# Will this change to a Trainium2 kernel pass its check?

The kernel runs 3 model parts in a row (fnetl, yuan, dsdec) on the 8 cores of one Trainium2 chip. It is written with Tile and Bass and kept as a source tree under src/, which a build step joins into one file. The check builds it, runs it in the instruction-level simulator with the race detector on, and compares the outputs with a reference. The source before the change passes.

## The change

~~~diff
--- a/src/common/constants.py
+++ b/src/common/constants.py
@@ -1,5 +1,5 @@
 import numpy as np
-from concourse import mybir
+from concourse import bass, mybir
 from src.common.stream import Load
 COPY = mybir.ActivationFunctionType.Copy
 IDENT, TURN_Y, TURN_D, CAUSAL, BLOCKS = 0, 128, 256, 384, 512
@@ -24,6 +24,11 @@
     for b in range(3):
         t[32 * b : 32 * b + 32, BLOCKS + b] = 1.0
     return t
+def own_mask(kit, row):
+    last = np.zeros((8 * 128, 1), np.float32)
+    last[7 * 128 :] = 1.0
+    table = kit.nc.inline_tensor(last, name="last_core")
+    return Load("MASK", kit.arena["MASK"], kit.arena["MASK"][:], table[bass.ds(row, 128), :])
 def vec(kit, name, first=0, count=None):
     at, blocks = VECTORS[name]
     return kit.arena["VECB"][:, at + first : at + first + (blocks if count is None else count)]
--- a/src/common/evacuate.py
+++ b/src/common/evacuate.py
@@ -1,5 +1,5 @@
 from src.common import fold
-def by_receiver(kit, s, blocks, banks, product, *, per_part, tokens):
+def by_receiver(kit, s, blocks, banks, product, *, per_part, tokens, after_part=None):
     nc, a, pe = kit.nc, kit.arena, kit.pe
     left = []
     for m in range(blocks):
@@ -17,4 +17,6 @@
         if m % per_part == per_part - 1:
             s.ends(kit.act, a[f"OUT{m // per_part}"])
             s.ends(kit.dve, a[f"OUT{m // per_part}"])
+            if after_part:
+                after_part(m // per_part)
 
--- a/src/common/exchange.py
+++ b/src/common/exchange.py
@@ -1,34 +1,41 @@
+from typing import NamedTuple
 from concourse import mybir
 from concourse.libnrt import PhysicalAddress, get_dma_mask_from_physical, logical_to_physical_core_id
 CORES = [list(range(8))]
 ARMS = 128
+class Part(NamedTuple):
+    src: object
+    dst: object
+    form: dict
+    slot: object = None
+def gather(src, dst):
+    return Part(src, dst, dict(repeat="R p f -> S p R f"))
+def scatter(src, dst):
+    return Part(src, dst, dict(rearrange="R p S f -> S p R f"))
+def to_root(src, dst, slot):
+    return Part(src, dst, {}, slot)
 class Exchange:
     def __init__(self, tc):
         self.tc = tc
-    def _send(self, parts, root=None, **form):
-        outs = [dst for _, dst in parts] + ([root[1]] if root else [])
+    def send(self, *parts):
+        outs = [part.dst for part in parts]
         with self.tc.collective(replica_groups=CORES, shared_outs=outs, sems=len(outs)) as cc:
-            steps = [
-                cc.remote_dma_broadcast_einops(dst, src, remote_sem=arrived, **form) for (src, dst), arrived in zip(parts, cc.sems)
-            ]
-            if root:
-                self._to_root(cc, cc.sems[len(parts)], *root)
-            for (_, dst), arrived, step in zip(parts, cc.sems, steps):
-                cc.wait_inc(arrived, step, acquire=[dst])
+            waits = []
+            for part, arrived in zip(parts, cc.sems):
+                if part.slot:
+                    self._to_root(cc, arrived, part)
+                else:
+                    waits.append((part, arrived, cc.remote_dma_broadcast_einops(part.dst, part.src, remote_sem=arrived, **part.form)))
+            for part, arrived, step in waits:
+                cc.wait_inc(arrived, step, acquire=[part.dst])
         self.tc.no_sync_barrier()
-    def gather(self, *parts, root=None, pattern="R p f -> S p R f"):
-        self._send(parts, root, repeat=pattern)
-    def scatter(self, *parts, root=None, pattern="R p S f -> S p R f"):
-        self._send(parts, root, rearrange=pattern)
-    def to_root(self, *root):
-        self._send((), root)
-    def _to_root(self, cc, arrived, src, dst, slot):
+    def _to_root(self, cc, arrived, part):
         for arm in self.tc.SwitchCoreId([mybir.EngineType.Pool], n=ARMS):
             rank, root = place_of(arm)
             engines = get_dma_mask_from_physical(int(arm), root.phys)
-            cc.remote_dma(slot(rank), src, remote_sem=arrived, pid=root.pnc, routing_id=root.rid, dma_engine_mask=engines)
+            cc.remote_dma(part.slot(rank), part.src, remote_sem=arrived, pid=root.pnc, routing_id=root.rid, dma_engine_mask=engines)
             if rank == 0:
-                cc.wait_inc(arrived, sum(masks_to_root(arm)), acquire=[dst])
+                cc.wait_inc(arrived, sum(masks_to_root(arm)), acquire=[part.dst])
     def on_root(self, engines):
         for arm in self.tc.SwitchCoreId(engines, n=ARMS):
             if place_of(arm)[0] == 0:
--- a/src/common/plan.py
+++ b/src/common/plan.py
@@ -7,20 +7,18 @@
     "C": 24576,
     "D": 16384,
     "F": 27648,
-    "H": 14336,
+    "H": 12288,
     "OUT": 10240,
     "IN": 10240,
     "W1": 2560,
-    "W2": 2560,
-    "W3": 1280,
-    "W4": 1280,
+    "W2": 6144,
     "W6": 4864,
     "W7": 1280,
     "W8": 1280,
     "W9": 1664,
     "W11": 4096,
     "W12": 768,
-    "W13": 3328,
+    "W13": 2304,
 }
 PLACES = {
     "CB": ("K", 0, (128, 640), bf),
@@ -38,6 +36,7 @@
     "LNR": ("K", 4320, (128, 160), f32),
     "GCR": ("K", 4960, (3, 512), bf),
     "QP": ("K", 5984, (128, 5, 3, 32), bf),
+    "MASK": ("K", 7488, (128, 1), f32),
     "ZERO": ("K", 6976, (128, 256), bf),
     "X": ("A", 0, (128, 5, 1024), bf),
     "CD": ("A", 10240, (128, 8, 1024), bf),
@@ -57,9 +56,9 @@
     "FOLD": ("H", 0, (128, 4, 256), bf),
     "VS": ("W1", 0, (128, 8, 80), f32),
     "CV": ("W2", 0, (128, 8, 80), f32),
-    "SQ": ("W3", 0, (128, 8, 80), bf),
-    "X1B0": ("W4", 0, (128, 4, 80), bf),
-    "X1B1": ("W4", 640, (128, 4, 80), bf),
+    "SQ": ("W2", 2560, (128, 8, 80), bf),
+    "X1B0": ("W2", 3840, (128, 4, 80), bf),
+    "X1B1": ("W2", 4480, (128, 4, 80), bf),
     "VB": ("W7", 0, (128, 8, 80), bf),
     "Y0T": ("W8", 0, (128, 8, 80), bf),
     "Y0G": ("F", 0, (80, 8, 1024), bf),
@@ -85,14 +84,15 @@
     "MIX": ("D", 14336, (128, 2, 320), bf),
     "X2": ("W1", 0, (128, 16, 40), f32),
     "HT": ("W2", 0, (128, 16, 40), f32),
-    "SQ2": ("W3", 0, (128, 16, 40), bf),
-    "H2T0": ("W4", 0, (128, 8, 40), bf),
-    "H2T1": ("W4", 640, (128, 8, 40), bf),
+    "SQ2": ("W2", 2560, (128, 16, 40), bf),
+    "H2T0": ("W2", 3840, (128, 8, 40), bf),
+    "H2T1": ("W2", 4480, (128, 8, 40), bf),
     "HID": ("W6", 0, (128, 6, 320), bf),
     "SG": ("W9", 0, (128, 2, 320), bf),
     "Y1T": ("W8", 0, (128, 16, 40), bf),
     "Y1R": ("W11", 0, (128, 2048), bf),
-    "Y1X": ("W12", 0, (128, 16, 24), bf),
+    "XM": ("W11", 0, (128, 16, 24), bf),
+    "P24": ("W7", 0, (128, 2, 8, 24), bf),
     "WG3": ("A", 0, (128, 16, 684), bf),
     "WU3": ("A", 21888, (128, 16, 684), bf),
     "LATT": ("B", 0, (128, 4, 3, 1024), bf),
@@ -103,22 +103,25 @@
     "ROT": ("F", 24576, (128, 3, 8, 64), bf),
     "WUK": ("H", 0, (128, 4, 256), bf),
     "WUV": ("H", 2048, (128, 4, 256), bf),
-    "WUKT": ("H", 4096, (128, 2, 512), bf),
-    "WO3": ("H", 6144, (128, 2, 2048), bf),
-    "GX": ("IN", 0, (128, 8, 384), bf),
+    "WUKT": ("B", 30720, (128, 2, 512), bf),
+    "WO3": ("H", 4096, (128, 2, 2048), bf),
+    "GX0": ("W2", 0, (128, 8, 192), bf),
+    "GX1": ("W2", 3072, (128, 8, 192), bf),
+    "X3T": ("W12", 0, (128, 16, 24), bf),
     "GO": ("OUT", 0, (128, 8, 384), bf),
     "X4": ("W1", 0, (128, 16, 24), f32),
     "HT3": ("W2", 0, (128, 16, 24), f32),
     "DR": ("W2", 0, (128, 576), f32),
-    "SQ3": ("W3", 0, (128, 16, 24), bf),
-    "H3T": ("W4", 0, (128, 16, 24), bf),
+    "SQ3": ("W2", 2560, (128, 16, 24), bf),
+    "H3T": ("W2", 3840, (128, 16, 24), bf),
     "PR": ("W6", 0, (128, 1040), bf),
     "PRT": ("W6", 2080, (128, 9, 96), bf),
     "CTX": ("W6", 3808, (128, 512), bf),
     "OS": ("W7", 0, (128, 16, 24), bf),
     "Y2T": ("W8", 0, (128, 16, 24), bf),
     "SG3": ("W9", 0, (128, 6, 24), f32),
-    "FS": ("W9", 576, (128, 16, 24), bf),
+    "FS0": ("W9", 576, (128, 8, 24), bf),
+    "FS1": ("W9", 960, (128, 8, 24), bf),
     "HID3": ("W9", 1344, (128, 6, 24), bf),
     "Y2R": ("W11", 0, (128, 2048), bf),
     "QS": ("W13", 0, (128, 8, 36), bf),
@@ -129,6 +132,6 @@
     "MX3": ("W13", 2112, (128, 2, 24), bf),
     "LNT": ("W13", 2208, (128, 5, 3), bf),
     "PD": ("W13", 2240, (128, 3), bf),
-    "LNB": ("W13", 2272, (128, 512), bf),
+    "LNB": ("D", 14592, (128, 512), bf),
 }
 
--- a/src/dsdec/config.py
+++ b/src/dsdec/config.py
@@ -7,7 +7,6 @@
 HID = 5472 // 8
 FT = [(128 * m, min(128, HID - 128 * m)) for m in range(6)]
 SCALE = 0.072168784
-LAST = 7
 ROW = 36
 ALL = ("core_a", "core_b", "hbm")
 SPEC = {
--- /dev/null
+++ b/src/dsdec/stage_enter.py
@@ -0,0 +1,21 @@
+from src.dsdec.config import KD
+def run(kit):
+    nc, a, pe, act, dve = kit.nc, kit.arena, kit.pe, kit.act, kit.dve
+    with kit.section("dsdec_enter") as s:
+        half = KD // 2
+        for part in range(2):
+            total = a.bank(part, 192)
+            for r in range(8):
+                ins = nc.tensor.matmul(total, a["CB"][:, :128], a[f"GX{part}"][:, r, :], start=r == 0, stop=r == 7)
+            line, engine = (act, nc.scalar) if part else (dve, nc.vector)
+            copy = nc.scalar.copy if part else nc.vector.tensor_copy
+            pe.hold(engine, pe.tick(ins))
+            s.ends(pe, a[f"GX{part}"])
+            x = a["X3T"][:, half * part : half * part + half, :]
+            line.tick(copy(x, total.rearrange("p (m t) -> p m t", m=half)))
+            s.ends(line, a["X3T"])
+        kit.stream.feed(20, after=(pe, pe.n))
+        s.last()
+        s.ends(pe, a["CB"])
+        s.ends_all(pe, act, dve)
+
--- a/src/dsdec/stage_ffn.py
+++ b/src/dsdec/stage_ffn.py
@@ -1,15 +1,14 @@
 from concourse import mybir
 from src.common.layout import cols, zero_tail
 from src.dsdec import small_norm
-from src.dsdec.config import B, FT, KD, LAST
+from src.dsdec.config import B, FT, KD
 ACTF, MULT = mybir.ActivationFunctionType, mybir.AluOpType.mult
 def run(kit):
     nc, a, pe, act, dve = kit.nc, kit.arena, kit.pe, kit.act, kit.dve
     with kit.section("dsdec_ffn") as s:
         ident, total = a["CB"][:, :128], a.bank(0, KD * B)
-        pe.tick(nc.tensor.matmul(total, ident, a["GX"][:, LAST, :], start=True, stop=False))
-        s.ends(pe, a["GX"])
-        kit.warm(s, 4, 4)
+        nc.tensor.matmul(total, ident, a["X3T"][:], start=True, stop=False)
+        kit.warm(s, 5, 4)
         dve.tick(zero_tail(nc.vector, a["HID3"]))
         for r in range(8):
             ins = nc.tensor.matmul(total, ident, a["GO"][:, r, :], start=False, stop=r == 7)
@@ -36,16 +35,21 @@
             gated = act.tick(nc.scalar.activation(a["SG3"][rows, m, :], gate[rows, m, :], ACTF.Silu))
             act.hold(nc.vector, gated)
             made = dve.tick(nc.vector.tensor_tensor(a["HID3"][rows, m, :], a["SG3"][rows, m, :], up[rows, m, :], MULT))
+        s.ends(pe, a["H3T"])
         dve.hold(nc.tensor, made)
-        out = a.bank(3, KD * B).rearrange("p (m t) -> p m t", m=KD)
-        for m in range(KD):
-            for k in range(len(FT)):
-                ins = nc.tensor.matmul(out[:, m, :], a["WDN"][:, k, cols(m)], a["HID3"][:, k, :], start=k == 0, stop=k == len(FT) - 1)
-        pe.hold(nc.scalar, pe.tick(ins))
-        act.tick(nc.scalar.copy(a["FS"][:], out))
-        s.ends(act, a["FS"])
+        for part in range(2):
+            out = a.bank(3 + part, KD // 2 * B).rearrange("p (m t) -> p m t", m=KD // 2)
+            for m in range(KD // 2):
+                for k in range(len(FT)):
+                    w = a["WDN"][:, k, cols(KD // 2 * part + m)]
+                    ins = nc.tensor.matmul(out[:, m, :], w, a["HID3"][:, k, :], start=k == 0, stop=k == len(FT) - 1)
+            line, engine = (act, nc.scalar) if part else (dve, nc.vector)
+            copy = nc.scalar.copy if part else nc.vector.tensor_copy
+            pe.hold(engine, pe.tick(ins))
+            line.tick(copy(a[f"FS{part}"][:], out))
+            s.ends(line, a[f"FS{part}"])
         s.last()
-        s.ends(pe, *a.get("GO", "CB", "SQ3", "ONES_B", "H3T", "WG3", "WU3", "HID3", "WDN"))
+        s.ends(pe, *a.get("X3T", "GO", "CB", "SQ3", "ONES_B", "WG3", "WU3", "HID3", "WDN"))
         s.ends(act, *a.get("SQ3", "LNR", "EPS", "SG3"))
         s.ends(dve, *a.get("X4", "HT3", "H3T", "LNR", "VECB", "SG3", "HID3"))
         s.ends_all(pe, act, dve)
--- a/src/dsdec/stage_finish.py
+++ b/src/dsdec/stage_finish.py
@@ -4,15 +4,16 @@
 def run(kit):
     nc, a, pe, act, dve = kit.nc, kit.arena, kit.pe, kit.act, kit.dve
     with kit.section("dsdec_finish") as s:
-        total = a.bank(0, KD * B)
         kit.warm(s, 4, 4)
-        for r in range(8):
-            ins = nc.tensor.matmul(total, a["CB"][:, :128], a["GX"][:, r, :], start=r == 0, stop=r == 7)
-        pe.hold(nc.vector, pe.tick(ins))
-        n = dve.tick(nc.vector.tensor_tensor(a["Y2T"][:], total.rearrange("p (m t) -> p m t", m=KD), a["X4"][:], ADD))
+        for part in range(2):
+            total, m = a.bank(part, 192), slice(KD // 2 * part, KD // 2 * part + KD // 2)
+            for r in range(8):
+                ins = nc.tensor.matmul(total, a["CB"][:, :128], a[f"GX{part}"][:, r, :], start=r == 0, stop=r == 7)
+            pe.hold(nc.vector, pe.tick(ins))
+            n = dve.tick(nc.vector.tensor_tensor(a["Y2T"][:, m, :], total.rearrange("p (m t) -> p m t", m=KD // 2), a["X4"][:, m, :], ADD))
         dve.hold(nc.tensor, n)
         for half in range(2):
-            rows = a.bank(1 + half, 1024, rows=B, dtype=BF)
+            rows = a.bank(2 + half, 1024, rows=B, dtype=BF)
             for j in range(8):
                 ins = nc.tensor.transpose(rows[:, 128 * j : 128 * j + 128], a["Y2T"][:, 8 * half + j, :], a["CB"][:, :128])
             line, engine = (dve, nc.vector) if half else (act, nc.scalar)
@@ -22,7 +23,7 @@
         s.ends(act, a["Y2R"])
         s.ends(dve, a["Y2R"])
         s.last()
-        s.ends(pe, *a.get("GX", "CB", "Y2T"))
+        s.ends(pe, *a.get("GX0", "GX1", "CB", "Y2T"))
         s.ends(dve, *a.get("X4", "Y2T"))
         s.ends_all(pe, act, dve)
 
--- a/src/dsdec/stage_queries.py
+++ b/src/dsdec/stage_queries.py
@@ -1,6 +1,6 @@
 from concourse import mybir
 from src.dsdec import small_norm
-from src.dsdec.config import B, DOWN, KC, KD, LAST, SCALE
+from src.dsdec.config import B, DOWN, KC, KD, SCALE
 ACTF = mybir.ActivationFunctionType
 def contract(kit, out, weights, first, count, moving):
     for k in range(KD):
@@ -11,14 +11,13 @@
 def run(kit):
     nc, a, pe, act, dve = kit.nc, kit.arena, kit.pe, kit.act, kit.dve
     with kit.section("dsdec_queries") as s:
-        x3, h = a["GX"][:, LAST, :].rearrange("p (m t) -> p m t", m=KD), a["H3T"]
+        x3, h = a["X3T"][:], a["H3T"]
         squared = act.tick(nc.scalar.activation(a["SQ3"][:], x3, ACTF.Square))
         dve.hold(nc.tensor, small_norm.run(kit, x3, "dsdec_g_a", a.bank(7, B), squared=squared))
         heads = a.bank(0, 4 * B).rearrange("p (j t) -> p j t", j=4)
         for j, (first, count) in enumerate(((0, 128), (192, 128), (128, 64), (320, 64))):
             ins = contract(kit, heads[:count, j, :], a["WQ3"], first, count, h)
         pe.hold(nc.scalar, pe.tick(ins))
-        kit.stream.feed(20, after=(pe, 1))
         nc.scalar.copy(a["QB"][:, 0:2, :], heads[:, 0:2, :])
         raw = act.tick(nc.scalar.copy(a["QB"][:64, 2:4, :], heads[:64, 2:4, :]))
         down = a.bank(1, B, rows=DOWN)
@@ -44,7 +43,7 @@
         s.ends(dve, a["QS"])
         s.last()
         s.ends(pe, *a.get("SQ3", "ONES_B", "H3T", "WQ3", "WKV", "WUKT", "QB", "M3"))
-        s.ends(act, *a.get("GX", "SQ3", "LNR", "EPS", "QB"))
-        s.ends(dve, *a.get("GX", "HT3", "H3T", "LNR", "VECB"))
+        s.ends(act, *a.get("X3T", "SQ3", "LNR", "EPS", "QB"))
+        s.ends(dve, *a.get("X3T", "HT3", "H3T", "LNR", "VECB"))
         s.ends_all(pe, act, dve)
 
--- a/src/fnetl/stage_rows.py
+++ b/src/fnetl/stage_rows.py
@@ -5,11 +5,12 @@
 from src.fnetl import dft
 from src.fnetl.config import ROWS
 MULT = mybir.AluOpType.mult
-def run(kit, row):
+def run(kit, rank):
     nc, a, pe, act, dve = kit.nc, kit.arena, kit.pe, kit.act, kit.dve
     with kit.section("fnetl_rows") as s:
-        own = kit.ins["fnetl_x"][bass.ds(row, ROWS), :]
-        constants.start_tables(kit, nc.scalar, [Load("XO", a["XO"], a["XO"][:ROWS, :], own)])
+        own = kit.ins["fnetl_x"][bass.ds(rank * ROWS, ROWS), :]
+        mask = constants.own_mask(kit, rank * 128)
+        constants.start_tables(kit, nc.scalar, [Load("XO", a["XO"], a["XO"][:ROWS, :], own), mask])
         kit.stream.feed(until="WK")
         nc.scalar.preload_act_table_set(norm.TABLES)
         identity = constants.cast_tables(kit)
--- a/src/schedule.py
+++ b/src/schedule.py
@@ -1,8 +1,9 @@
 from concourse import mybir
+from src.common.exchange import gather, scatter, to_root
 from src.common.kit import Kit
 from src.dsdec import config as dsdec_config
 from src.dsdec import loads as dsdec_loads
-from src.dsdec import stage_attend, stage_cache, stage_out, stage_queries
+from src.dsdec import stage_attend, stage_cache, stage_enter, stage_out, stage_queries
 from src.dsdec import stage_ffn as dsdec_ffn
 from src.dsdec import stage_finish as dsdec_finish
 from src.fnetl import config as fnetl_config
@@ -25,23 +26,21 @@
     dsdec(kit)
     assert not kit.stream.pending, kit.stream.pending[0].key
 def gather_halves(kit, name):
-    kit.exchange.gather(*((flat(kit.arena[f"{name}{part}"]), kit.arena[f"IN{part}"][:]) for part in range(2)))
+    kit.exchange.send(*(gather(flat(kit.arena[f"{name}{part}"]), kit.arena[f"IN{part}"][:]) for part in range(2)))
 def scatter_parts(kit):
-    kit.exchange.scatter(*((kit.arena[f"OUT{part}"][:], kit.arena[f"IN{part}"][:]) for part in range(2)))
+    kit.exchange.send(*(scatter(kit.arena[f"OUT{part}"][:], kit.arena[f"IN{part}"][:]) for part in range(2)))
 def store(kit, out, rows):
     for _ in kit.exchange.on_root([mybir.EngineType.SP]):
         kit.nc.sync.dma_start(out, rows, max_dma_last_dim=2048)
 def fnetl(kit):
-    row = kit.nc.scalar.partition_id() * fnetl_config.ROWS
-    stage_rows.run(kit, row)
+    stage_rows.run(kit, kit.nc.scalar.partition_id())
     gather_halves(kit, "X1B")
     stage_ffn.run(kit)
     scatter_parts(kit)
     stage_norm.run(kit)
 def yuan(kit):
-    a = kit.arena
-    rows = (a["Y0R"][:80, :], a["Y0G"][:], lambda r: a["Y0G"][:, r, :])
-    kit.exchange.gather((flat(a["ZN"]), a["GZ"][:]), root=rows)
+    a, send = kit.arena, kit.exchange.send
+    send(gather(flat(a["ZN"]), a["GZ"][:]), to_root(a["Y0R"][:80, :], a["Y0G"][:], lambda r: a["Y0G"][:, r, :]))
     prepare.turn_angles(kit, 0)
     stage_attention.run(kit)
     store(kit, kit.outs[0][:, :].rearrange("(r p) f -> p r f", r=8), a["Y0G"][:])
@@ -49,25 +48,26 @@
     yuan_norm.run(kit)
     gather_halves(kit, "H2T")
     yuan_ffn.run(kit)
-    scatter_parts(kit)
+    last_rows = [gather(a["P24"][:, part].rearrange("p m t -> p (m t)"), a[f"GX{part}"][:]) for part in range(2)]
+    rows = [scatter(a[f"OUT{part}"][:], a[f"IN{part}"][:]) for part in range(2)]
+    send(last_rows[0], rows[0], last_rows[1], rows[1])
+def dsdec(kit):
+    nc, a, send = kit.nc, kit.arena, kit.exchange.send
     stage_cache.prepare_weights(kit)
-    stage_finish.run(kit)
-def dsdec(kit):
-    nc, a, exchange = kit.nc, kit.arena, kit.exchange
-    exchange.gather((flat(a["Y1X"]), a["GX"][:]))
+    stage_enter.run(kit)
+    stage_queries.run(kit)
+    send(scatter(a["QS"][:], a["GQ"][:]))
     stage_cache.turn_sequence(kit, 1)
-    stage_queries.run(kit)
-    y1 = nc.dram_tensor("y1_rows", [320, 2048], mybir.dt.bfloat16)
-    rows = (a["Y1R"][:40, :], y1[:, :], lambda r: y1[40 * r : 40 * r + 40, :])
-    exchange.scatter((a["QS"][:], a["GQ"][:]), root=rows)
     stage_cache.turn_sequence(kit, 2)
     stage_attend.run(kit)
-    exchange.scatter((a["CS"][:], a["GC"][:]))
+    send(scatter(a["CS"][:], a["GC"][:]))
+    stage_finish.run(kit)
     stage_out.run(kit)
-    exchange.gather((flat(a["OS"]), a["GO"][:]))
+    y1 = nc.dram_tensor("y1_rows", [320, 2048], mybir.dt.bfloat16)
+    send(gather(flat(a["OS"]), a["GO"][:]), to_root(a["Y1R"][:40, :], y1[:, :], lambda r: y1[40 * r : 40 * r + 40, :]))
     dsdec_ffn.run(kit)
     store(kit, kit.outs[1][:, :], y1[:, :])
-    exchange.to_root(flat(a["FS"]), a["GX"][:], lambda r: a["GX"][:, r, :])
+    send(*(to_root(flat(a[f"FS{part}"]), a[f"GX{part}"][:], lambda r, part=part: a[f"GX{part}"][:, r, :]) for part in range(2)))
     dsdec_finish.run(kit)
     nc.sync.dma_start(kit.outs[2][:, :], a["Y2R"][:24, :])
 
--- a/src/yuan/config.py
+++ b/src/yuan/config.py
@@ -6,6 +6,7 @@
 HID = F // 8
 FT = [(128 * m, min(128, HID - 128 * m)) for m in range(6)]
 TT = [(0, 120), (120, 120), (240, 80)]
+LATE = 16
 SCALE = 0.088388348
 ALL = ("core_a", "core_b", "hbm")
 SPEC = {
--- a/src/yuan/stage_ffn.py
+++ b/src/yuan/stage_ffn.py
@@ -1,7 +1,7 @@
 from concourse import mybir
 from src.common import evacuate, norm
 from src.common.layout import cols, zero_tail
-from src.yuan.config import FT, KD, ROWS, T
+from src.yuan.config import FT, KD, LATE, ROWS, T
 SILU, MULT = mybir.ActivationFunctionType.Silu, mybir.AluOpType.mult
 BANKS = ((0, 1), (2, 3), (4, 5), (6, 7))
 def run(kit):
@@ -45,14 +45,20 @@
             for k in range(len(FT)):
                 if m == 0:
                     dve.hold(nc.tensor, made[k])
-                ins = nc.tensor.matmul(out, a["WDN"][:, k, cols(m)], a["HID"][:, k, :], start=k == 0, stop=k == len(FT) - 1)
-            return ins
+                nc.tensor.matmul(out, a["WDN"][:, k, cols(m)], a["HID"][:, k, :], start=k == 0, stop=False)
+            return nc.tensor.matmul(out[:, T - 24 :], a["CB"][:, :128], a["XM"][:, m, :], start=False, stop=True)
+        def last_rows(part):
+            act.hold(nc.vector)
+            dve.chain()
+            late = a[f"OUT{part}"][:, 7, :].rearrange("p (m t) -> p m t", m=8)[:, :, LATE:]
+            dve.tick(nc.vector.tensor_copy(a["P24"][:, part], late))
+            s.ends(dve, a["P24"])
         dve.hold(nc.tensor, made[2])
         kit.stream.hold(nc.tensor, "WDN")
-        evacuate.by_receiver(kit, s, KD, (4, 5, 6, 7, 0, 1, 2, 3), product, per_part=8, tokens=ROWS)
+        evacuate.by_receiver(kit, s, KD, (4, 5, 6, 7, 0, 1, 2, 3), product, per_part=8, tokens=ROWS, after_part=last_rows)
         s.last()
         s.ends(pool, a["HID"])
-        s.ends(pe, *a.get("HID", "WDN"))
+        s.ends(pe, *a.get("HID", "WDN", "XM", "CB"))
         s.ends(act, a["SG"])
         s.ends(dve, *a.get("SG", "HID"))
         s.ends_all(pe, act, dve)
--- a/src/yuan/stage_finish.py
+++ b/src/yuan/stage_finish.py
@@ -12,12 +12,7 @@
             line, engine = (act, nc.scalar) if part else (dve, nc.vector)
             copy = nc.scalar.copy if part else nc.vector.tensor_copy
             pe.hold(engine, full)
-            if part == 0:
-                kit.stream.feed(9, after=(pe, full))
             n = line.tick(copy(a["Y1T"][:, m, :], a.bank(part, 320).rearrange("p (m t) -> p m t", m=KZ)))
-            line.chain()
-            line.tick(copy(a["Y1X"][:, m, :], a["Y1T"][:, m, 16:40]))
-            s.ends(line, a["Y1X"])
             line.hold(nc.tensor, n)
             rows = a.bank(2 + part, 1024, rows=ROWS, dtype=mybir.dt.bfloat16)
             for j in range(KZ):
--- a/src/yuan/stage_norm.py
+++ b/src/yuan/stage_norm.py
@@ -1,7 +1,7 @@
 from concourse import mybir
 from src.common import fold, norm
 from src.common.constants import vec
-from src.yuan.config import D, KZ, ROWS
+from src.yuan.config import D, KZ, LATE, ROWS
 from src.yuan.enter import z_rows
 ACTF, ALU = mybir.ActivationFunctionType, mybir.AluOpType
 def run(kit):
@@ -33,9 +33,13 @@
             m, out = slice(KZ * part, KZ * part + KZ), a[f"H2T{part}"]
             dve.tick(nc.vector.tensor_tensor(out[:], a["HT"][:, m, :], norm.over(rate, KZ), ALU.mult))
             s.ends(dve, out)
+        late = a["X2"][:, :, LATE:]
+        dve.tick(nc.vector.tensor_scalar_mul(a["XM"][:], late, a["MASK"][:]))
+        dve.chain()
+        dve.tick(nc.vector.tensor_tensor(late, late, a["XM"][:], ALU.subtract))
         s.last()
         s.ends(pe, *a.get("Y0T", "SQ2", "ONES_B", "CB"))
         s.ends(act, *a.get("SQ2", "LNR", "EPS"))
-        s.ends(dve, *a.get("X2", "HT", "LNR", "VECB"))
+        s.ends(dve, *a.get("XM", "MASK", "X2", "HT", "LNR", "VECB"))
         s.ends_all(pe, act, dve)
 
~~~

## Review

The diff moves the PE release of H3T ahead of s.last() in src/dsdec/stage_ffn.py, splits FS into FS0 and FS1, and reads X3T in the first product of that stage. Which engines read or write H3T, X3T and FS there, and what does small_norm receive?

~~~text
$ cat -n src/dsdec/stage_ffn.py | sed -n '1,55p'
1	from concourse import mybir
2	from src.common.layout import cols, zero_tail
3	from src.dsdec import small_norm
4	from src.dsdec.config import B, FT, KD, LAST
5	ACTF, MULT = mybir.ActivationFunctionType, mybir.AluOpType.mult
6	def run(kit):
7	    nc, a, pe, act, dve = kit.nc, kit.arena, kit.pe, kit.act, kit.dve
8	    with kit.section("dsdec_ffn") as s:
9	        ident, total = a["CB"][:, :128], a.bank(0, KD * B)
10	        pe.tick(nc.tensor.matmul(total, ident, a["GX"][:, LAST, :], start=True, stop=False))
11	        s.ends(pe, a["GX"])
12	        kit.warm(s, 4, 4)
13	        dve.tick(zero_tail(nc.vector, a["HID3"]))
14	        for r in range(8):
15	            ins = nc.tensor.matmul(total, ident, a["GO"][:, r, :], start=False, stop=r == 7)
16	        x4 = total.rearrange("p (m t) -> p m t", m=KD)
17	        pe.hold(nc.scalar, pe.tick(ins))
18	        squared = act.tick(nc.scalar.activation(a["SQ3"][:], x4, ACTF.Square))
19	        act.hold(nc.vector, squared)
20	        dve.tick(nc.vector.tensor_copy(a["X4"][:], x4))
21	        dve.chain()
22	        dve.hold(nc.tensor, small_norm.run(kit, a["X4"][:], "dsdec_g_m", a.bank(7, B), squared=squared))
23	        nc.scalar.preload_act_table(ACTF.Silu)
24	        pe.hold(nc.sync)
25	        gate, up = (a.bank(bank, len(FT) * B).rearrange("p (m t) -> p m t", m=len(FT)) for bank in (1, 2))
26	        for out, name in ((gate, "WG3"), (up, "WU3")):
27	            for m, (first, count) in enumerate(FT):
28	                for k in range(KD):
29	                    ins = nc.tensor.matmul(out[:count, m, :], a[name][:, k, first : first + count], a["H3T"][:, k, :], start=k == 0, stop=k == KD - 1)
30	            if name == "WG3":
31	                pe.hold(nc.scalar, pe.tick(ins))
32	        pe.hold(nc.vector, pe.tick(ins))
33	        dve.chain()
34	        parts = ((slice(0, 128), slice(0, 5)), (slice(0, FT[5][1]), slice(5, 6)))
35	        for rows, m in parts:
36	            gated = act.tick(nc.scalar.activation(a["SG3"][rows, m, :], gate[rows, m, :], ACTF.Silu))
37	            act.hold(nc.vector, gated)
38	            made = dve.tick(nc.vector.tensor_tensor(a["HID3"][rows, m, :], a["SG3"][rows, m, :], up[rows, m, :], MULT))
39	        dve.hold(nc.tensor, made)
40	        out = a.bank(3, KD * B).rearrange("p (m t) -> p m t", m=KD)
41	        for m in range(KD):
42	            for k in range(len(FT)):
43	                ins = nc.tensor.matmul(out[:, m, :], a["WDN"][:, k, cols(m)], a["HID3"][:, k, :], start=k == 0, stop=k == len(FT) - 1)
44	        pe.hold(nc.scalar, pe.tick(ins))
45	        act.tick(nc.scalar.copy(a["FS"][:], out))
46	        s.ends(act, a["FS"])
47	        s.last()
48	        s.ends(pe, *a.get("GO", "CB", "SQ3", "ONES_B", "H3T", "WG3", "WU3", "HID3", "WDN"))
49	        s.ends(act, *a.get("SQ3", "LNR", "EPS", "SG3"))
50	        s.ends(dve, *a.get("X4", "HT3", "H3T", "LNR", "VECB", "SG3", "HID3"))
51	        s.ends_all(pe, act, dve)
~~~

In src/dsdec/stage_ffn.py, PE reads H3T at line 29, ACT reads banks and writes SQ3, and small_norm receives X4, a gain, bank 7 and the tick of the square; X3T replaces GX at line 10. The hunks rest on section, ends, last, hold and tick. Where in src are these and the arena defined?

~~~text
$ grep -rnE '^class |^    def |^def (warm|section|zero_tail|flat|over|by_receiver|copy_out|run)' src/common
src/common/evacuate.py:2:def by_receiver(kit, s, blocks, banks, product, *, per_part, tokens):
src/common/norm.py:4:def over(ap, blocks):
src/common/section.py:1:class Section:
src/common/section.py:2:    def __init__(self, kit, name):
src/common/section.py:5:    def __enter__(self):
src/common/section.py:13:    def ends(self, line, *tensors):
src/common/section.py:15:    def ends_all(self, *lines):
src/common/section.py:18:    def at(self, sem, value, tensors):
src/common/section.py:20:    def last(self):
src/common/section.py:26:    def __exit__(self, *exc):
src/common/kit.py:6:class Kit:
src/common/kit.py:7:    def __init__(self, tc, ins, outs):
src/common/kit.py:18:    def section(self, name):
src/common/kit.py:20:    def warm(self, s, bank, microseconds):
src/common/arena.py:5:class Arena:
src/common/arena.py:6:    def __init__(self, nc):
src/common/arena.py:18:    def __getitem__(self, name):
src/common/arena.py:28:    def get(self, *names):
src/common/arena.py:30:    def bank(self, i, cols, *, rows=128, at=0, dtype=mybir.dt.float32):
src/common/lines.py:1:class Line:
src/common/lines.py:2:    def __init__(self, tc, engine, name):
src/common/lines.py:6:    def tick(self, instruction):
src/common/lines.py:10:    def hold(self, engine, count=None):
src/common/lines.py:12:    def chain(self):
src/common/stream.py:7:class Stream:
src/common/stream.py:8:    def __init__(self, tc):
src/common/stream.py:16:    def enter(self, section):
src/common/stream.py:18:    def plan(self, *lists):
src/common/stream.py:21:    def feed(self, size=None, *, until=None, after=None):
src/common/stream.py:30:    def aside(self, engine, loads):
src/common/stream.py:37:    def start(self, load):
src/common/stream.py:47:    def hold(self, engine, *keys):
src/common/layout.py:9:def zero_tail(engine, t):
src/common/exchange.py:5:class Exchange:
src/common/exchange.py:6:    def __init__(self, tc):
src/common/exchange.py:8:    def _send(self, parts, root=None, **form):
src/common/exchange.py:19:    def gather(self, *parts, root=None, pattern="R p f -> S p R f"):
src/common/exchange.py:21:    def scatter(self, *parts, root=None, pattern="R p S f -> S p R f"):
src/common/exchange.py:23:    def to_root(self, *root):
src/common/exchange.py:25:    def _to_root(self, cc, arrived, src, dst, slot):
(41 lines in all)
~~~

The classes lie in small files of src/common, such as section.py, lines.py, arena.py, stream.py and kit.py. Before those, the moves of WUKT to B, LNB to D, the shorter H and W13, and IN0 and IN1 living longer must be placed: which other tiles of src/common/plan.py lie in B, D, H, IN and W13, and how large are the first pools?

~~~text
$ grep -rnE '^    "(K|A|B)": |\("(B|D|H|IN|W13)", ' src/common/plan.py
4:    "K": 7552,
5:    "A": 44032,
6:    "B": 32768,
55:    "WU1": ("D", 0, (128, 8, 512), bf),
56:    "WD1": ("D", 8192, (128, 4, 1024), bf),
57:    "FOLD": ("H", 0, (128, 4, 256), bf),
68:    "IN0": ("IN", 0, (128, 8, 320), bf),
69:    "IN1": ("IN", 5120, (128, 8, 320), bf),
72:    "WQ": ("B", 0, (128, 16, 256), bf),
73:    "WK": ("B", 8192, (128, 16, 256), bf),
74:    "WV": ("B", 16384, (128, 16, 256), bf),
75:    "WO": ("B", 24576, (128, 2, 2048), bf),
78:    "GZ": ("IN", 0, (128, 8, 320), bf),
79:    "GZC": ("IN", 5120, (128, 8, 320), bf),
80:    "PTT": ("D", 0, (128, 2, 3, 320), bf),
81:    "V": ("D", 3840, (128, 3, 256), bf),
82:    "P": ("D", 5376, (128, 2, 3, 320), bf),
83:    "QK": ("D", 9216, (128, 4, 320), bf),
84:    "AB": ("D", 11776, (128, 2, 2, 320), bf),
85:    "MIX": ("D", 14336, (128, 2, 320), bf),
98:    "LATT": ("B", 0, (128, 4, 3, 1024), bf),
99:    "ROTT": ("B", 24576, (128, 3, 1024), bf),
100:    "WQ3": ("D", 0, (128, 16, 384), bf),
101:    "WKV": ("D", 12288, (128, 16, 72), bf),
104:    "WUK": ("H", 0, (128, 4, 256), bf),
105:    "WUV": ("H", 2048, (128, 4, 256), bf),
106:    "WUKT": ("H", 4096, (128, 2, 512), bf),
107:    "WO3": ("H", 6144, (128, 2, 2048), bf),
108:    "GX": ("IN", 0, (128, 8, 384), bf),
124:    "QS": ("W13", 0, (128, 8, 36), bf),
125:    "GQ": ("W13", 576, (128, 8, 36), bf),
126:    "CS": ("W13", 1152, (128, 8, 24), bf),
127:    "GC": ("W13", 1536, (128, 8, 24), bf),
128:    "QB": ("W13", 1920, (128, 4, 24), bf),
129:    "MX3": ("W13", 2112, (128, 2, 24), bf),
130:    "LNT": ("W13", 2208, (128, 5, 3), bf),
131:    "PD": ("W13", 2240, (128, 3), bf),
132:    "LNB": ("W13", 2272, (128, 512), bf),
~~~

ROTT in B ends at 24576+3*1024*2=30720, where WUKT begins; WKV in D ends at 12288+16*72*2=14592, where LNB begins; GX is the one dsdec tile in IN. Open: the MASK wait, PSUM stop flags, W2 sharing, and feed(9) removed with feed(20) moved. Which feeds, holds and plans does the stream see in src?

~~~text
$ grep -rnE 'stream\.(feed|hold|plan|aside|enter|start|pending)|start_tables|cast_tables|\.aside\(' src
src/schedule.py:22:    kit.stream.plan(fnetl_loads.plan(kit), yuan_loads.plan(kit), dsdec_loads.plan(kit))
src/schedule.py:26:    assert not kit.stream.pending, kit.stream.pending[0].key
src/common/section.py:10:        self.kit.stream.enter(self)
src/common/constants.py:30:def start_tables(kit, engine, extra):
src/common/constants.py:33:    kit.stream.start(Load("IDF", a["IDF"], a["IDF"][:], table[:, 0:128]))
src/common/constants.py:37:    kit.stream.aside(engine, loads + extra)
src/common/constants.py:38:def cast_tables(kit):
src/common/constants.py:39:    nc, dve, a, hold = kit.nc, kit.dve, kit.arena, kit.stream.hold
src/common/constants.py:48:    kit.stream.hold(nc.vector, "TABF")
src/common/constants.py:50:    kit.stream.hold(nc.tensor, "VECR")
src/fnetl/stage_rows.py:12:        constants.start_tables(kit, nc.scalar, [Load("XO", a["XO"], a["XO"][:ROWS, :], own)])
src/fnetl/stage_rows.py:13:        kit.stream.feed(until="WK")
src/fnetl/stage_rows.py:15:        identity = constants.cast_tables(kit)
src/fnetl/stage_ffn.py:83:        kit.stream.feed(until="WV", after=(pe, 2))
src/fnetl/stage_ffn.py:84:        kit.stream.feed(24)
src/fnetl/dft.py:7:    nc, a, pe, act, dve, hold = kit.nc, kit.arena, kit.pe, kit.act, kit.dve, kit.stream.hold
src/dsdec/stage_cache.py:35:        kit.stream.aside(nc.scalar, [Load("M3S", a["M3S"], a["M3S"][8:72, :], m3)])
src/dsdec/stage_attend.py:86:        kit.stream.feed(until="WD3", after=(pe, counts[0]))
src/dsdec/stage_queries.py:21:        kit.stream.feed(20, after=(pe, 1))
src/yuan/stage_ffn.py:26:                kit.stream.feed(until="WO3", after=(pe, pe.tick(ins)))
src/yuan/stage_ffn.py:42:        kit.stream.feed(32, after=(pe, full))
src/yuan/stage_ffn.py:51:        kit.stream.hold(nc.tensor, "WDN")
src/yuan/stage_attention.py:10:        kit.stream.feed(40, after=(pe, 2))
src/yuan/stage_finish.py:16:                kit.stream.feed(9, after=(pe, full))
src/yuan/prepare.py:15:                kit.stream.hold(nc.scalar, place)
~~~

The sizes in src/common/plan.py leave no byte overlap for WUKT and LNB with live neighbours in B and D. The feed hunks turn on the class Stream in src/common/stream.py, named by the earlier listing. Does size count loads, what does after guard, and how does a reader wait for a load such as MASK?

~~~text
$ cat -n src/common/stream.py | sed -n '1,62p'
1	from collections import namedtuple
2	RING = 12
3	Load = namedtuple("Load", "key target dst src")
4	Ticket = namedtuple("Ticket", "section sem value")
5	def kilobytes(load):
6	    return load.dst.free_nbytes() / 1024
7	class Stream:
8	    def __init__(self, tc):
9	        self.nc = tc.nc
10	        self.sems = [tc.alloc_semaphore(f"stream_{i}") for i in range(RING)]
11	        self.counts = [0] * RING
12	        self.turn = 0
13	        self.section = None
14	        self.pending, self.tickets = [], {}
15	        self.side, self.side_count = tc.alloc_semaphore("stream_side"), 0
16	    def enter(self, section):
17	        self.section, self.counts, self.side_count = section, [0] * RING, 0
18	    def plan(self, *lists):
19	        for loads in lists:
20	            self.pending += loads
21	    def feed(self, size=None, *, until=None, after=None):
22	        if after:
23	            after[0].hold(self.nc.sync, after[1])
24	        if until:
25	            size = sum(map(kilobytes, self.pending[: 1 + max(i for i, x in enumerate(self.pending) if x.key == until)]))
26	        while self.pending and size >= kilobytes(self.pending[0]) - 0.01:
27	            load = self.pending.pop(0)
28	            size -= kilobytes(load)
29	            self.start(load)
30	    def aside(self, engine, loads):
31	        for load in loads:
32	            engine.dma_start(load.dst, load.src).then_inc(self.side, 16)
33	        self.side_count += 16 * len(loads)
34	        for load in loads:
35	            self.section.at(self.side, self.side_count, (load.target,))
36	            self.tickets[load.key] = [Ticket(self.section, self.side, self.side_count)]
37	    def start(self, load):
38	        engine = self.nc.sync
39	        i = self.turn % RING
40	        self.turn += 1
41	        if self.counts[i]:
42	            engine.wait_ge(self.sems[i], self.counts[i])
43	        engine.dma_start(load.dst, load.src).then_inc(self.sems[i], 16)
44	        self.counts[i] += 16
45	        self.section.at(self.sems[i], self.counts[i], (load.target,))
46	        self.tickets.setdefault(load.key, []).append(Ticket(self.section, self.sems[i], self.counts[i]))
47	    def hold(self, engine, *keys):
48	        for ticket in (t for key in keys for t in self.tickets[key]):
49	            if ticket.section is self.section:
50	                engine.wait_ge(ticket.sem, ticket.value)
~~~

size is a sum of kilobytes, tickets guard readers of the same section, and section.at hands each load target, MASK included, to the section. Feed(20) now runs ahead of turn_sequence(1), whose sources matter. Which tiles do the loads of src/dsdec fill, and which do stage_cache and stage_attend name in that folder?

~~~text
$ grep -rnE 'Load\(|pending|yield|^def |Loads?|feed\(|"(LAT|LATT|ROT|ROTT|WUKT|LNB|WD3|WDN|WUK|WUV|WO3|NAT|WQ3|WKV|LNT)"|a\.get' src/dsdec
src/dsdec/stage_out.py:3:def run(kit):
src/dsdec/stage_out.py:11:                    mixed[:, head, :], a["WUV"][:, k, 128 * head : 128 * head + 128], got[:, :, k, :, head], start=k == 0, stop=k == KC - 1
src/dsdec/stage_out.py:19:                    out[:, m, :], a["WO3"][:, head, cols(m)], a["MX3"][:, head, :], start=head == 0, stop=head == 1
src/dsdec/stage_out.py:25:        s.ends(pe, *a.get("GC", "WUV", "WO3", "MX3"))
src/dsdec/stage_cache.py:4:from src.common.stream import Load
src/dsdec/stage_cache.py:7:def turn_tiles(kit, banks, jobs):
src/dsdec/stage_cache.py:22:def prepare_weights(kit):
src/dsdec/stage_cache.py:35:        kit.stream.aside(nc.scalar, [Load("M3S", a["M3S"], a["M3S"][8:72, :], m3)])
src/dsdec/stage_cache.py:37:        jobs = [(a["WUKT"][:, h, :], [a["WUK"][:, k, 128 * h : 128 * h + 128] for k in range(KC)], 128) for h in range(2)]
src/dsdec/stage_cache.py:40:        s.ends(pe, *a.get("WUK", "LAT", "ROT", "CB"))
src/dsdec/stage_cache.py:41:        s.ends(act, *a.get("WUKT", "LATT", "ROTT"))
src/dsdec/stage_cache.py:42:        s.ends(dve, *a.get("WUKT", "LATT", "ROTT", "QP", "M3", "M3S", "TURN3"))
src/dsdec/stage_cache.py:44:def sequence_jobs(kit, b):
src/dsdec/stage_cache.py:47:        tiles = [a["LAT"][:, b, t, cols(k)] for t in range(TILES)]
src/dsdec/stage_cache.py:48:        jobs.append((a["LATT"][:, k, b, :], tiles, 128))
src/dsdec/stage_cache.py:49:    return jobs + [(a["ROTT"][:64, b, :], [a["ROT"][:, b, t, :] for t in range(TILES)], 64)]
src/dsdec/stage_cache.py:50:def turn_sequence(kit, b):
src/dsdec/stage_cache.py:55:        s.ends(pe, *a.get("LAT", "ROT", "CB"))
src/dsdec/stage_cache.py:56:        s.ends(act, *a.get("LATT", "ROTT"))
src/dsdec/stage_cache.py:57:        s.ends(dve, *a.get("LATT", "ROTT"))
src/dsdec/stage_ffn.py:6:def run(kit):
src/dsdec/stage_ffn.py:43:                ins = nc.tensor.matmul(out[:, m, :], a["WDN"][:, k, cols(m)], a["HID3"][:, k, :], start=k == 0, stop=k == len(FT) - 1)
src/dsdec/stage_ffn.py:48:        s.ends(pe, *a.get("GO", "CB", "SQ3", "ONES_B", "H3T", "WG3", "WU3", "HID3", "WDN"))
src/dsdec/stage_ffn.py:49:        s.ends(act, *a.get("SQ3", "LNR", "EPS", "SG3"))
src/dsdec/stage_ffn.py:50:        s.ends(dve, *a.get("X4", "HT3", "H3T", "LNR", "VECB", "SG3", "HID3"))
src/dsdec/stage_finish.py:4:def run(kit):
src/dsdec/stage_finish.py:25:        s.ends(pe, *a.get("GX", "CB", "Y2T"))
src/dsdec/stage_finish.py:26:        s.ends(dve, *a.get("X4", "Y2T"))
src/dsdec/small_norm.py:6:def run(kit, src, gain, total, *, squared):
src/dsdec/stage_attend.py:8:def scores(kit, half):
src/dsdec/stage_attend.py:13:            q, keys = (a["QP"][:, k, b, :], a["LATT"][:, k, b, cols]) if k < KC else (a["QP"][:64, k, b, :], a["ROTT"][:64, b, cols])
src/dsdec/stage_attend.py:17:def new_score(kit):
src/dsdec/stage_attend.py:23:            ins = nc.tensor.matmul(out, a["QP"][:rows, k, b, :], a["LNT"][:rows, k, b : b + 1], start=k == 0, stop=k == KC)
src/dsdec/stage_attend.py:25:def softmax(kit, counts):
src/dsdec/stage_attend.py:47:def context(kit, done, fresh):
src/dsdec/stage_attend.py:72:                p, lat = prt[:, t, 32 * b : 32 * b + 32], a["LAT"][:, b, t, :]
src/dsdec/stage_attend.py:74:                p, lat = prt[:MINE, t, 32 * b : 32 * b + 32], a["LNB"][:MINE, :]
src/dsdec/stage_attend.py:77:def run(kit):
src/dsdec/stage_attend.py:86:        kit.stream.feed(until="WD3", after=(pe, counts[0]))
src/dsdec/stage_attend.py:105:        s.ends(pe, *a.get("QP", "LATT", "ROTT", "GQ", "CB", "LNB", "M3S", "LNT", "PR", "PD", "PRT", "LAT", "CTX"))
(74 lines in all)
~~~

The lines show LAT, LATT and ROTT in use by stage_cache and attend, ROT by stage_cache, and of the load targets of src/dsdec M3S alone, so that risk stays open. The releases now split between engines, and PE's earlier release of H3T, rest on src/common/section.py. What do ends, at, last and ends_all do, and what is reset on entry?

~~~text
$ cat -n src/common/section.py | sed -n '1,45p'
1	class Section:
2	    def __init__(self, kit, name):
3	        self.kit, self.done = kit, {}
4	        self.guard = kit.tc.tile_critical(name=name, done=self.done)
5	    def __enter__(self):
6	        for line in self.kit.lines:
7	            line.n = 0
8	        self.kit.arena.touched.clear()
9	        self.kit.arena.used.clear()
10	        self.kit.stream.enter(self)
11	        self.guard.__enter__()
12	        return self
13	    def ends(self, line, *tensors):
14	        self.at(line.sem, line.n, tensors)
15	    def ends_all(self, *lines):
16	        for line in lines:
17	            self.ends(line, *(self.kit.arena.banks[i] for i in sorted(self.kit.arena.touched)))
18	    def at(self, sem, value, tensors):
19	        self.done.setdefault((sem, value), []).extend(t[:] for t in tensors)
20	    def last(self):
21	        for line in self.kit.lines:
22	            if line.n:
23	                line.chain()
24	                line.tick(line.engine.nop())
25	                self.at(line.sem, line.n, ())
26	    def __exit__(self, *exc):
27	        listed = {t.name for tensors in self.done.values() for t in tensors}
28	        missing = {name for name in self.kit.arena.used if self.kit.arena.placed[name].name not in listed}
29	        assert exc[0] or not missing, f"done= leaves out {sorted(missing)}: the section would drain"
30	        for line in self.kit.lines:
31	            assert exc[0] or not line.n or (line.sem, line.n) in self.done, "last() is missing"
32	        return self.guard.__exit__(*exc)
~~~

HT3, SQ3 and H3T now share W2 with GX0 and GX1, and src/dsdec/stage_ffn.py calls small_norm at line 22 just before PE reads H3T. In what order does small_norm read its source and write HT3 and H3T, and on which engines?

~~~text
$ cat -n src/dsdec/small_norm.py | sed -n '1,30p'
1	from concourse import mybir
2	from src.common import norm
3	from src.common.constants import vec
4	from src.dsdec.config import B, D, KD
5	ACTF, ALU = mybir.ActivationFunctionType, mybir.AluOpType
6	def run(kit, src, gain, total, *, squared):
7	    nc, a, pe, act, dve = kit.nc, kit.arena, kit.pe, kit.act, kit.dve
8	    dve.tick(nc.vector.tensor_tensor(a["HT3"][:], src, norm.along(vec(kit, gain), B), ALU.mult))
9	    act.hold(nc.tensor, squared)
10	    pe.hold(nc.scalar, pe.tick(norm.column_sum(kit, total, a["SQ3"][:])))
11	    count, rate = norm.inverse_rms(kit, total, B, D)
12	    act.hold(nc.vector, count)
13	    dve.chain()
14	    return dve.tick(nc.vector.tensor_tensor(a["H3T"][:], a["HT3"][:], norm.over(rate, KD), ALU.mult))
~~~

small_norm writes HT3 on DVE, sums SQ3 on PE and writes H3T on DVE; section.ends records tick and tensor, so H3T is freed after the up products and by DVE at its end. Outside the root, GX0 and GX1 are read after HT3, SQ3 and H3T wrote W2. Which page says what a stale SBUF read or an unstopped PSUM group means?

~~~text
$ grep -rnE 'another tensor|stale|uninit|unwritten|never written|shared_outs|shadow|stop=|NaN|nan_|not written|written by' docs
(library or docs, not printed)
~~~

docs/trainium-docs/memories/02-psum.md:113 says that the simulator needs stop to close a group; in the changed yuan product the matmul with stop=True covers 24 columns. The stale-read answer was not shown. Which library lines decide whether a partly stopped PSUM group, or SBUF bytes of another tensor, are refused on reading?

~~~text
$ grep -rnE 'accumulation group|accumulation_group|open group|group is open|group_open|pending_zero|zero_region|skip_group_check|another tensor|overwritten by|uninitiali[sz]ed|unwritten|poison|nan_fill|detect_uninit' lib/concourse
(library or docs, not printed)
~~~

lib/concourse/timeline_sim.py:176 names an uninitialised-read check and lib/concourse/bass_interp.py carries the simulator. HT3 bytes read as bf16 through GX0 outside the root could be NaN. Which finite, uninitialised or group checks does bass_interp.py make, and over which cores?

~~~text
$ grep -rnE 'require_finite|require_nnan|check_finite|isnan|isfinite|check_uninit|uninit|last_mm|stop_flag|def .*(race|stale|nan)' lib/concourse/bass_interp.py
(library or docs, not printed)
~~~

lib/concourse/bass_interp.py:5033-5034 sets the finite and not-NaN checks on by default and passes them on at 5137-5138; those lines name neither a group check nor the cores. The stale read through GX0 weighs most now. What do the library's declarations say of these flags and of the uninitialised-read check: values read or written, and bytes or tensors?

~~~text
$ grep -rnE 'check_uninitialized_reads|require_finite|require_nnan|[Nn]on-?finite|reads? of (SBUF|PSUM|uninit|another)|not been written|since (it was )?(released|freed|allocated)' lib/concourse
(library or docs, not printed)
~~~

lib/concourse/timeline_sim.py:173-178 sets finite, not-NaN and uninitialised-read checks on by default, the last with an exemption for SBUF and PSUM tensors by listed name beginnings, a list empty by default; the shown lines do not define ownership of bytes. Left open: the tile acquisition in Tile, the load targets of feed(20), the partial PSUM stop, and src/common/arena.py. Does the check stop at the read of GX0 outside the root?

## Verdict

1. The change moves GX from IN to GX0 and GX1 in W2 at 0 and 3072, each 8*192*2=3072 bytes, and merges the norm tiles into W2.
2. Placement: ROTT ends at 24576+6144=30720, where WUKT begins; WKV ends at 12288+2304=14592, where LNB begins.
3. MASK: stream.py:35 lists the load target with its section, and the reader lies in another section. The wait itself is Tile's and was not read. H3T is freed by PE after the tick of small ffn line 32, and by DVE after last().
4. Still open: the product that stops 24 of 320 PSUM columns (02-psum.md:113), and the targets of feed(20).
5. Heaviest risk: the final to_root sends fill GX0 and GX1 on the root. dsdec_finish has no on_root guard and PE reads both tiles on every core that runs it. Before, GX in IN still held its own gathered values elsewhere.
6. Now small_norm.py:8 writes HT3 at W2 0..1536, stage_ffn.py:18 SQ3 at 2560..3328, and small_norm.py:14 H3T at 3840..4608, after the first gather. Outside the root PE then reads those bytes as GX0 and GX1.
7. Likely a bad read; failing that check, f32 halves read as bf16 likely give NaN.

Forecast: bad read.

## The check

~~~text
tile_stack_fnetl_yuan_dsdec.py: 41 modules, 1745 lines
E   concourse.bass_interp.WorkerFailure: Worker process crashed during simulation: 2 (exit code 1), 3 (exit code 1), 5 (exit code 1), 6 (exit code 1), 7 (exit code 1)
E   Worker 2 raised RuntimeError: Attempt to read data for sbuf tensor timed_kernel/GX0_2322 (id: 83) accessed memory that's potentially conflicting with
E     - timed_kernel/HT3_2472 (debug: Some(OpDebugInfo(OpDebugInfoData { op_name: None, tensorizer_id: None, filename: Some("tile_stack_fnetl_yuan_dsdec.py"), lineno: Some(215), bass_funcname: Some("common_arena__Arena.__getitem__"), kernel_name: Some("test_tile_stack_fnetl_yuan_dsdec:timed_kernel"), 
E    [len(self.mem_ids) = 118]
E   caused by RuntimeError: in instruction I-3952: OpDebugInfo(OpDebugInfoData { op_name: None, tensorizer_id: None, filename: Some("tile_stack_fnetl_yuan_dsdec.py"), lineno: Some(900), bass_funcname: Some("dsdec_stage_finish__run"), kernel_name: Some("test_tile_stack_fnetl_yuan_dsdec:timed_kernel"), 
E   (The other workers' errors are in this exception's `raised`, and on stderr.)
1 failed
~~~

## Finding the cause

The run names a read of GX0 over bytes last written through HT3, in dsdec_stage_finish, on worker 2, and lists workers 3, 5, 6 and 7 as crashed too: the predicted bad read. Moving the later writers of W2 is one way to keep GX0 and GX1 intact. Which tiles of the changed plan lie in W2, W6, W8 and W11?

~~~text
$ grep -rnE '"(W2|W6|W8|W11)"' src/common/plan.py
14:    "W2": 6144,
15:    "W6": 4864,
17:    "W8": 1280,
19:    "W11": 4096,
58:    "CV": ("W2", 0, (128, 8, 80), f32),
59:    "SQ": ("W2", 2560, (128, 8, 80), bf),
60:    "X1B0": ("W2", 3840, (128, 4, 80), bf),
61:    "X1B1": ("W2", 4480, (128, 4, 80), bf),
63:    "Y0T": ("W8", 0, (128, 8, 80), bf),
86:    "HT": ("W2", 0, (128, 16, 40), f32),
87:    "SQ2": ("W2", 2560, (128, 16, 40), bf),
88:    "H2T0": ("W2", 3840, (128, 8, 40), bf),
89:    "H2T1": ("W2", 4480, (128, 8, 40), bf),
90:    "HID": ("W6", 0, (128, 6, 320), bf),
92:    "Y1T": ("W8", 0, (128, 16, 40), bf),
93:    "Y1R": ("W11", 0, (128, 2048), bf),
94:    "XM": ("W11", 0, (128, 16, 24), bf),
108:    "GX0": ("W2", 0, (128, 8, 192), bf),
109:    "GX1": ("W2", 3072, (128, 8, 192), bf),
113:    "HT3": ("W2", 0, (128, 16, 24), f32),
114:    "DR": ("W2", 0, (128, 576), f32),
115:    "SQ3": ("W2", 2560, (128, 16, 24), bf),
116:    "H3T": ("W2", 3840, (128, 16, 24), bf),
117:    "PR": ("W6", 0, (128, 1040), bf),
118:    "PRT": ("W6", 2080, (128, 9, 96), bf),
119:    "CTX": ("W6", 3808, (128, 512), bf),
121:    "Y2T": ("W8", 0, (128, 16, 24), bf),
126:    "Y2R": ("W11", 0, (128, 2048), bf),
~~~

For a move of the writers, the new place should hold no tile on the same bytes that the same section uses or that a later section still reads. Which lines of src name DR, HT3, SQ3, H3T, PR, PRT, CTX, HID, XM and Y1R?

~~~text
$ grep -rnE '"(DR|HT3|SQ3|H3T|PR|PRT|CTX|HID|XM|Y1R)"' src
src/schedule.py:67:    send(gather(flat(a["OS"]), a["GO"][:]), to_root(a["Y1R"][:40, :], y1[:, :], lambda r: y1[40 * r : 40 * r + 40, :]))
src/common/plan.py:90:    "HID": ("W6", 0, (128, 6, 320), bf),
src/common/plan.py:93:    "Y1R": ("W11", 0, (128, 2048), bf),
src/common/plan.py:94:    "XM": ("W11", 0, (128, 16, 24), bf),
src/common/plan.py:113:    "HT3": ("W2", 0, (128, 16, 24), f32),
src/common/plan.py:114:    "DR": ("W2", 0, (128, 576), f32),
src/common/plan.py:115:    "SQ3": ("W2", 2560, (128, 16, 24), bf),
src/common/plan.py:116:    "H3T": ("W2", 3840, (128, 16, 24), bf),
src/common/plan.py:117:    "PR": ("W6", 0, (128, 1040), bf),
src/common/plan.py:118:    "PRT": ("W6", 2080, (128, 9, 96), bf),
src/common/plan.py:119:    "CTX": ("W6", 3808, (128, 512), bf),
src/dsdec/stage_ffn.py:17:        squared = act.tick(nc.scalar.activation(a["SQ3"][:], x4, ACTF.Square))
src/dsdec/stage_ffn.py:28:                    ins = nc.tensor.matmul(out[:count, m, :], a[name][:, k, first : first + count], a["H3T"][:, k, :], start=k == 0, stop=k == KD - 1)
src/dsdec/stage_ffn.py:38:        s.ends(pe, a["H3T"])
src/dsdec/stage_ffn.py:52:        s.ends(pe, *a.get("X3T", "GO", "CB", "SQ3", "ONES_B", "WG3", "WU3", "HID3", "WDN"))
src/dsdec/stage_ffn.py:53:        s.ends(act, *a.get("SQ3", "LNR", "EPS", "SG3"))
src/dsdec/stage_ffn.py:54:        s.ends(dve, *a.get("X4", "HT3", "H3T", "LNR", "VECB", "SG3", "HID3"))
src/dsdec/small_norm.py:8:    dve.tick(nc.vector.tensor_tensor(a["HT3"][:], src, norm.along(vec(kit, gain), B), ALU.mult))
src/dsdec/small_norm.py:10:    pe.hold(nc.scalar, pe.tick(norm.column_sum(kit, total, a["SQ3"][:])))
src/dsdec/small_norm.py:14:    return dve.tick(nc.vector.tensor_tensor(a["H3T"][:], a["HT3"][:], norm.over(rate, KD), ALU.mult))
src/dsdec/stage_attend.py:39:        ins = nc.scalar.activation(a["PR"][:ROWS, cols], bank, ACTF.Exp, bias=low, accum_out=total[:, i : i + 1])
src/dsdec/stage_attend.py:45:    fresh = dve.tick(nc.vector.tensor_scalar_mul(a["PD"][:ROWS, :], a["CB"][:ROWS, BLOCKS : BLOCKS + 3], a["PR"][:ROWS, 1024:1025]))
src/dsdec/stage_attend.py:49:    ident, prt = a["CB"], a["PRT"]
src/dsdec/stage_attend.py:56:            ins = nc.tensor.transpose(turned[:, ROWS * t : ROWS * t + ROWS], a["PR"][:ROWS, at : at + 128], ident[:ROWS, :ROWS])
src/dsdec/stage_attend.py:94:        mixed = act.tick(nc.scalar.mul(a["CTX"][:ROWS, :], a.bank(6, 512, rows=ROWS), rate))
src/dsdec/stage_attend.py:98:            ins = nc.tensor.transpose(turned[:, ROWS * k : ROWS * k + ROWS], a["CTX"][:ROWS, cols(k)], a["CB"][:ROWS, :ROWS])
src/dsdec/stage_attend.py:105:        s.ends(pe, *a.get("QP", "LATT", "ROTT", "GQ", "CB", "LNB", "M3S", "LNT", "PR", "PD", "PRT", "LAT", "CTX"))
src/dsdec/stage_attend.py:106:        s.ends(act, *a.get("DR", "STAT", "EPS", "PR", "PRT", "CTX"))
src/dsdec/stage_attend.py:107:        s.ends(dve, *a.get("GQ", "QP", "LNB", "GCR", "LNT", "STAT", "PR", "PD", "PRT", "CB"))
src/dsdec/stage_queries.py:14:        x3, h = a["X3T"][:], a["H3T"]
src/dsdec/stage_queries.py:15:        squared = act.tick(nc.scalar.activation(a["SQ3"][:], x3, ACTF.Square))
src/dsdec/stage_queries.py:45:        s.ends(pe, *a.get("SQ3", "ONES_B", "H3T", "WQ3", "WKV", "WUKT", "QB", "M3"))
src/dsdec/stage_queries.py:46:        s.ends(act, *a.get("X3T", "SQ3", "LNR", "EPS", "QB"))
src/dsdec/stage_queries.py:47:        s.ends(dve, *a.get("X3T", "HT3", "H3T", "LNR", "VECB"))
src/dsdec/new_token.py:12:    act.tick(nc.scalar.activation(a["DR"][:MINE, :LATENT], rows[:, :LATENT], ACTF.Square, accum_out=total))
src/yuan/stage_ffn.py:12:        pool.tick(zero_tail(nc.gpsimd, a["HID"]))
src/yuan/stage_ffn.py:40:            made.append(dve.tick(nc.vector.tensor_tensor(a["HID"][:count, m, :], gated, a.bank(BANKS[m % 4][1], T, rows=count), MULT)))
src/yuan/stage_ffn.py:48:                nc.tensor.matmul(out, a["WDN"][:, k, cols(m)], a["HID"][:, k, :], start=k == 0, stop=False)
src/yuan/stage_ffn.py:49:            return nc.tensor.matmul(out[:, T - 24 :], a["CB"][:, :128], a["XM"][:, m, :], start=False, stop=True)
src/yuan/stage_ffn.py:60:        s.ends(pool, a["HID"])
(47 lines in all)
~~~

The search lists 40 of its 47 lines on the tile users. Whether distinct names at one place are distinct tensors rests on src/common/arena.py, which the message names as common_arena__Arena.__getitem__. How does the arena place and create a tile?

~~~text
$ cat -n src/common/arena.py | sed -n '1,45p'
1	from concourse import mybir
2	from src.common.plan import PLACES, REGIONS
3	BANK = 512
4	SIZE = {mybir.dt.bfloat16: 2, mybir.dt.float32: 4}
5	class Arena:
6	    def __init__(self, nc):
7	        self.nc, self.placed = nc, {}
8	        total = sum(REGIONS.values())
9	        nc.alloc_sbuf_tensor("arena", [128, total], mybir.dt.uint8, align_bytes=64)
10	        base = nc.sbuf_base - total
11	        self.start = {}
12	        for name, size in REGIONS.items():
13	            self.start[name] = base
14	            base += size
15	        self.touched = set()
16	        self.used = set()
17	        self.banks = [nc.alloc_psum_tensor(f"bank{i}", [128, BANK], mybir.dt.float32) for i in range(8)]
18	    def __getitem__(self, name):
19	        self.used.add(name)
20	        if name not in self.placed:
21	            region, offset, shape, dtype = PLACES[name]
22	            size = SIZE[dtype]
23	            for n in shape[1:]:
24	                size *= n
25	            assert offset + size <= REGIONS[region], (name, offset + size, REGIONS[region])
26	            self.placed[name] = self.nc.alloc_sbuf_tensor_at(name, list(shape), dtype, offset=self.start[region] + offset)
27	        return self.placed[name]
28	    def get(self, *names):
29	        return [self[name] for name in names]
30	    def bank(self, i, cols, *, rows=128, at=0, dtype=mybir.dt.float32):
31	        self.touched.add(i)
32	        whole = self.banks[i][:]
33	        return (whole if dtype == mybir.dt.float32 else whole.bitcast(dtype))[:rows, at : at + cols]
~~~

W6 holds HID, PR, PRT and CTX, W11 holds XM, Y1R and Y2R, and src/common/arena.py:26 makes each name its own tensor at fixed bytes. queries and small ffn name none of the W6 tiles, and attend none of the W11 ones in the printed lines. Does moving HT3, SQ3, H3T and DR out of W2 keep GX0 and GX1 readable?

The message names a read of GX0 in dsdec_stage_finish over bytes last written through HT3, on worker 2; workers 3, 5, 6 and 7 are listed as crashed, their errors not printed. src/common/plan.py:108-109 put GX0 and GX1 at W2 0..6144, and lines 113-116 put HT3, DR, SQ3 and H3T over them. First the gather fills GX0 and GX1 on every core and dsdec_enter reads them. Then src/dsdec/small_norm.py:8 writes HT3, in queries and again in dsdec_ffn. The last send is to_root, so it refills GX0 and GX1 on the root core, while src/dsdec/stage_finish.py reads them on the other cores as well. GX lay in IN before the change and kept its gathered bytes there. The move of GX into W2 set it off.

~~~diff
--- a/src/common/plan.py
+++ b/src/common/plan.py
@@ -110,10 +110,10 @@
     "X3T": ("W12", 0, (128, 16, 24), bf),
     "GO": ("OUT", 0, (128, 8, 384), bf),
     "X4": ("W1", 0, (128, 16, 24), f32),
-    "HT3": ("W2", 0, (128, 16, 24), f32),
-    "DR": ("W2", 0, (128, 576), f32),
-    "SQ3": ("W2", 2560, (128, 16, 24), bf),
-    "H3T": ("W2", 3840, (128, 16, 24), bf),
+    "HT3": ("W6", 0, (128, 16, 24), f32),
+    "DR": ("W11", 0, (128, 576), f32),
+    "SQ3": ("W6", 1536, (128, 16, 24), bf),
+    "H3T": ("W6", 2304, (128, 16, 24), bf),
     "PR": ("W6", 0, (128, 1040), bf),
     "PRT": ("W6", 2080, (128, 9, 96), bf),
     "CTX": ("W6", 3808, (128, 512), bf),
~~~

The check likely passes: after the gather no later tile of the plan lies in W2, so every core still holds GX0 and GX1 as written through those tensors. HT3, SQ3 and H3T end at 3072 of 4864 bytes in W6, and DR at 2304 of 4096 in W11.

~~~text
tile_stack_fnetl_yuan_dsdec.py: 41 modules, 1745 lines
Relative error of output 0 in the simulator: 2.731e-03
Relative error of output 1 in the simulator: 6.265e-03
Relative error of output 2 in the simulator: 7.225e-03
1 passed
~~~

## Why

The change places GX0 and GX1 in W2, where src/common/plan.py also put HT3, DR, SQ3 and H3T. The gather fills both tiles on every core; then src/dsdec/small_norm.py:8 writes HT3 over GX0 bytes. The final to_root send refills them on the root, but src/dsdec/stage_finish.py has no root guard, and worker 2 read GX0 over bytes last written through HT3, as its error states. With HT3, SQ3 and H3T in W6 and DR in W11 the check passed. The four moved together, so the runs do not isolate whether SQ3, H3T or DR alone would have failed it.

In these runs, tiles gathered on every core, refilled on the root and also read elsewhere held where no other tile wrote their bytes between gather and last read, and failed where HT3 did.

Read before the verdict: src/dsdec/stage_ffn.py:1-55, src/common/stream.py:1-62, src/common/section.py:1-45, src/dsdec/small_norm.py:1-30.
